# Will this change to a Trainium2 kernel pass its check?

The kernel runs 4 model parts in a row (deberta, fastc, griffin, zamba) on the 8 cores of one Trainium2 chip. It is written with Tile and Bass and kept as a source tree under src/, which a build step joins into one file. The check builds it, runs it in the instruction-level simulator with the race detector on, and compares the outputs with a reference. The source before the change passes.

## The change

~~~diff
--- a/src/common/exchange.py
+++ b/src/common/exchange.py
@@ -15,18 +15,18 @@
     def __init__(self, buf, place, src=None):
         self.buf, self.place, self.src = buf, place, src
 class Window:
-    def __init__(self, kit, dsts, root=None):
-        self.kit, self.dsts, self.root = kit, dsts, root
-        outs = [*dsts.values()] + ([root.buf] if root else [])
+    def __init__(self, kit, dsts, roots=()):
+        self.kit, self.dsts, self.roots = kit, dsts, roots
+        outs = [*dsts.values()] + [root.buf for root in roots]
         self.block = kit.tc.collective(replica_groups=GROUPS, shared_outs=outs, sems=len(outs))
         self.cc = self.block.__enter__()
-        self.sems = dict(zip([*dsts, "root"], self.cc.sems))
+        self.sems = dict(zip([*dsts, *range(len(roots))], self.cc.sems))
     def post(self, name, src, **pattern):
         cc, dst, sem = self.cc, self.dsts[name], self.sems[name]
         inc = cc.remote_dma_broadcast_einops(dst, src, remote_sem=sem, **pattern)
         cc.wait_inc(sem, inc, acquire=[dst])
-    def deliver(self, src):
-        cc, root, sem = self.cc, self.root, self.sems["root"]
+    def deliver(self, src, i=0):
+        cc, root, sem = self.cc, self.roots[i], self.sems[i]
         for arm in self.kit.tc.SwitchCoreId([mybir.EngineType.Pool]):
             rank, pa, mask = route_to_root(arm)
             cc.remote_dma(root.place(rank), src, remote_sem=sem, pid=pa.pnc, routing_id=pa.rid, dma_engine_mask=mask)
--- a/src/common/export.py
+++ b/src/common/export.py
@@ -7,6 +7,10 @@
     buf = k.nc.dram_tensor(f"root_out{index}", [a * 128, CORES * f], BF)[:, :]
     parts = buf.rearrange("(a p) f -> p a f", p=128)
     return Part(buf, lambda r: parts[:, :, r * f : (r + 1) * f])
-def store(k, index, part):
-    k.nc.sync.dma_start(out=k.outs[index][:, :], in_=part.buf, cond=k.rank("sync") < 1)
+def tile(k, index, t, f):
+    buf = k.nc.dram_tensor(f"root_out{index}_{t}", [128, CORES * f], BF)[:, :]
+    return Part(buf, lambda r: buf[:, r * f : (r + 1) * f])
+def store(k, index, part, first=0):
+    n = part.buf.shape[0]
+    k.nc.sync.dma_start(out=k.outs[index][first : first + n, :], in_=part.buf, cond=k.rank("sync") < 1)
 
--- a/src/common/kit.py
+++ b/src/common/kit.py
@@ -27,10 +27,10 @@
     def idle(self, count):
         for _ in range(min(count, len(self.jobs))):
             self.jobs.pop(0)()
-    def open(self, root=None, **dsts):
+    def open(self, *roots, **dsts):
         if self.window:
             self.window.close()
-        self.window = Window(self, dsts, root)
+        self.window = Window(self, dsts, roots)
     def __getitem__(self, name):
         return self.t[name]
 
--- a/src/griffin/plan.py
+++ b/src/griffin/plan.py
@@ -17,7 +17,7 @@
         s("g_x1", 2 * ROW, "g.out", "z.out"), s("g_x1g", HROW, "g.out", "g.mlp", copies=2), s("g_hall", KD * HROW, "g.in", "g.end", copies=2),
         s("g_ss8", 2 * HROW, "g.in", "g.end", copies=2), s("g_got", KD * HROW, "g.in", "z.out", copies=2),
         s("g_t", 2 * HROW, "g.mlp", "g.end", copies=2), s("g_gl", 2 * HROW, "g.mlp", "g.end", copies=2), s("g_glr", 2 * HROW, "g.mlp", "g.end", copies=2),
-        s("g_hid", MH * HROW, "g.mlp", "g.end", copies=2), s("g_part", KD * HROW, "g.down", "z.in", copies=2), s("y2T", ROW, "g.end", "z.out"), s("g_rows", ROW, "z.out", "z.end"),
+        s("g_hid", MH * HROW, "g.mlp", "g.end", copies=2), s("g_part", KD * HROW, "g.down", "z.in", copies=2), s("y2T", ROW, "g.end", "z.out"), s("g_rows", ROW, "z.conv", "z.out"),
     ]
     out += [s("g_" + n, 2 * HROW, "g.gate", "g.scan", copies=2) for n in ("thr", "thi", "keep", "q", "iu")] + [s("g_trail", 2 * HROW, "g.gate", "g.scan", copies=4)]
     out += Columns.spans("g_cols", 25, "d.in", "f.ffn1", "g.end")
--- a/src/schedule.py
+++ b/src/schedule.py
@@ -82,31 +82,34 @@
         k.idle(2)
     export.store(k, 1, y1)
     g_mlp.down(k, 0, g_mlp.hidden(k, 0))
-def gate(k):
-    k.idle(8)
-    z_inproj.gate(k)
 def zamba(k):
-    y2, y3 = export.columns(k, 2, 4, 128), export.columns(k, 3, 2, 256)
+    y2, y3 = export.columns(k, 2, 4, 128), [export.tile(k, 3, t, 256) for t in range(2)]
     hid = g_mlp.hidden(k, 1)
     g_mlp.finish(k, 0)
     z_inproj.gather(k)
     g_mlp.down(k, 1, hid)
     z_inproj.norm_factor(k)
     k.idle(len(k.jobs) - 8)
+    z_output.expect(k, y2)
     z_inproj.project(k)
     z_inproj.residual(k)
     z_inproj.convolution(k)
-    z_output.expect(k, y2)
-    z_ssd.run(k, lambda: gate(k))
+    g_mlp.finish(k, 1)
+    k.window.deliver(g_mlp.rows(k)[:])
+    k.idle(8)
+    z_inproj.gate(k)
+    export.store(k, 2, y2)
+    z_ssd.run(k)
+    z_output.residual_rows(k)
     z_output.squares(k)
-    g_mlp.finish(k, 1)
     z_output.project(k)
-    k.window.deliver(g_mlp.rows(k)[:])
-    export.store(k, 2, y2)
-    k.open(y3)
-    k.window.deliver(z_output.finish(k)[:])
+    z_output.norm_factors(k)
+    k.open(*y3)
+    for t in range(2):
+        k.window.deliver(z_output.finish(k, t)[:], t)
     k.window.close()
-    export.store(k, 3, y3)
+    for t in range(2):
+        export.store(k, 3, y3[t], 128 * t)
 def run(tc, ins, outs):
     k = Kit(tc, ins, outs)
     k.add, k.ds = ALU.add, ds
--- a/src/zamba/inproj.py
+++ b/src/zamba/inproj.py
@@ -22,9 +22,9 @@
     nc, rb, banks = k.nc, k["z_rb"], Banks(k, [0, 1, 2, 3])
     u = k.sb("z_u", [128, TILES, TOKENS + PAD + 1])
     nc.vector.memset(u[:, :, :PAD], 0.0)
+    steps(k, product(k, banks, 2 * CH + 2 * STATE, HEADS), rb)
     for i in range(TILES):
         nc.vector.tensor_tensor(out=u[:, i, PAD : PAD + TOKENS], in0=product(k, banks, CH + i * 128, 128)[:], in1=rb[:], op=ALU.mult)
-    steps(k, product(k, banks, 2 * CH + 2 * STATE, HEADS), rb)
 def gate(k):
     nc, gz, banks = k.nc, k.sb("z_gz", [128, HEADS, TOKENS]), Banks(k, [2, 3])
     for i in range(HEADS):
--- a/src/zamba/output.py
+++ b/src/zamba/output.py
@@ -1,37 +1,43 @@
 from src.common import rms
 from src.common.arena import Banks
 from src.common.kit import ALU, BF, F32
-from src.common.matmul import accumulate
 from src.common.reduce import add_up
-from src.zamba.config import EPS, FT, HEADS, INNER, TOKENS
+from src.zamba.config import D, EPS, HEADS, INNER, TOKENS
+TT, OWN, N = TOKENS // 128, D // 8, 512
+def expect(k, root):
+    k.open(root, got=k.sb("z_got", [128, 8, TT * OWN])[:], ss=k.sb("zo_ss8", [8, TOKENS], F32)[:])
+def residual_rows(k):
+    ps, x = k.ps(6, [128, TT, OWN], BF), k.sb("z_xrows", [128, TT, OWN])
+    for t in range(TT):
+        for j in range(2):
+            k.nc.tensor.transpose(ps[:, t, j * 128 : (j + 1) * 128], k["z_x"][:, j, t * 128 : (t + 1) * 128], k["ident"][:])
+    k.nc.vector.tensor_copy(out=x[:], in_=ps[:])
 def squares(k):
     k.window.post("ss", rms.own_squares(k, "zo", 6, [m[:] for m in k["z_mgs"]])[:], repeat="R p t -> S (R p) t")
 def project(k):
     nc, mo = k.nc, k["z_mo"]
-    banks, part = Banks(k, [0, 1, 2, 3]), k.sb("z_part", [128, FT, TOKENS])
-    for f in range(FT):
-        w = k.stream.get(f"z_wo{f // 8}")
-        ps = banks.take([128, TOKENS], F32)
-        accumulate(nc, ps[:], [(w[:, h, (f % 8) * 128 : (f % 8 + 1) * 128], mo[:, h, :]) for h in range(HEADS)])
-        if f % 2:
-            nc.scalar.copy(out=part[:, f, :], in_=ps[:])
-        else:
-            nc.vector.tensor_copy(out=part[:, f, :], in_=ps[:])
-    k.window.post("got", part[:].rearrange("p f t -> p (f t)"), rearrange="R p (S n) -> S p R n")
-def finish(k):
-    nc, rb = k.nc, rms.spread(k, "zo", 7, k["zo_ss8"], INNER, EPS)
-    red = k.ps(0, [128, 2 * TOKENS], F32)
-    add_up(k, red[:], k["z_got"])
-    t, y3T = k.sb("z_yt", [128, 2, TOKENS], F32), k.sb("y3T", [128, 2, TOKENS])
-    for j in range(2):
-        nc.vector.tensor_tensor(out=t[:, j, :], in0=red[:, j * TOKENS : (j + 1) * TOKENS], in1=rb[:], op=ALU.mult)
-        nc.vector.tensor_tensor(out=y3T[:, j, :], in0=t[:, j, :], in1=k["z_x"][:, j, :], op=ALU.add)
-    ps, out = k.ps(4, [128, 2, 256], BF), k.sb("z_rows", [128, 2, 256])
-    for a in range(2):
-        for j in range(2):
-            nc.tensor.transpose(ps[:, a, j * 128 : (j + 1) * 128], y3T[:, j, a * 128 : (a + 1) * 128], k["ident"][:])
-    nc.vector.tensor_copy(out=out[:], in_=ps[:])
+    banks, part = Banks(k, [0, 1, 2, 3]), k.sb("z_part", [128, 8, TT, OWN])
+    for c in range(D // N):
+        w = k.stream.get(f"z_wo{c // 2}")
+        for t in range(TT):
+            ps = banks.take([128, N], F32)
+            for h in range(HEADS):
+                nc.tensor.matmul(ps[:], lhsT=mo[:, h, t * 128 : (t + 1) * 128], rhs=w[:, h, c % 2 * N : (c % 2 + 1) * N], start=h == 0, stop=h == HEADS - 1)
+            out, src = part[:, 2 * c : 2 * c + 2, t, :], ps[:].rearrange("p (s f) -> p s f", s=2)
+            if t:
+                nc.scalar.copy(out=out, in_=src)
+            else:
+                nc.vector.tensor_copy(out=out, in_=src)
+    k.window.post("got", part[:].rearrange("p s t f -> p (s t f)"), rearrange="R p (S n) -> S p R n")
+def norm_factors(k):
+    ps, r = k.ps(7, [128, TT], F32), k.sb("z_rstd", [128, TT], F32)
+    for t in range(TT):
+        k.nc.tensor.matmul(ps[:, t : t + 1], lhsT=k["zo_ss8"][:, t * 128 : (t + 1) * 128], rhs=k["ones8"][:, 0:1], start=True, stop=True)
+    k.nc.vector.tensor_scalar(out=r[:], in0=ps[:], scalar1=1.0 / INNER, scalar2=EPS, op0=ALU.mult, op1=ALU.add)
+    k.nc.gpsimd.tensor_tensor(out=r[:], in0=r[:], in1=k["neghalf"][:].broadcast_to([128, TT]), op=ALU.pow)
+def finish(k, t):
+    ps, out = k.ps(t, [128, OWN], F32), k.sb("y3", [128, OWN])
+    add_up(k, ps[:], k["z_got"][:, :, t * OWN : (t + 1) * OWN])
+    k.nc.vector.scalar_tensor_tensor(out=out[:], in0=ps[:], scalar=k["z_rstd"][:, t : t + 1], in1=k["z_xrows"][:, t, :], op0=ALU.mult, op1=ALU.add)
     return out
-def expect(k, root):
-    k.open(root, got=k.sb("z_got", [128, 8, 2 * TOKENS])[:], ss=k.sb("zo_ss8", [8, TOKENS], F32)[:])
 
--- a/src/zamba/plan.py
+++ b/src/zamba/plan.py
@@ -8,14 +8,14 @@
 def spans():
     s = Span
     out = [
-        s("z_h", KB * ROW, "g.in", "z.ssd"), s("z_ss8", 2 * ROW, "g.in", "z.proj"), s("z_x", 2 * ROW, "z.proj", "z.end"), s("z_wf", KB * COLS * 2, "g.in", "z.ssd"), s("z_gains", 2 * KB * 256, "f.ffn1", "z.ssd"),
+        s("z_h", KB * ROW, "g.in", "z.ssd"), s("z_ss8", 2 * ROW, "g.in", "z.proj"), s("z_x", 2 * ROW, "z.proj", "z.out"), s("z_wf", KB * COLS * 2, "g.in", "z.ssd"), s("z_gains", 2 * KB * 256, "f.ffn1", "z.ssd"),
         s("z_diag", TAPS * TILES * 256, "f.ffn1", "z.conv"), s("z_mask", 384 * 2, "d.end", "z.ssd"), s("z_sel", HEADS * 512, "d.end", "z.ssd"), s("z_one", 4 * TOKENS, "d.end", "z.ssd"),
         s("z_negA", 4, "f.ffn1", "z.ssd"), s("z_skip", 4 * HEADS, "f.ffn1", "z.ssd"), s("z_skip16", 2 * HEADS, "d.in", "f.ffn1"),
-        s("z_gz", HEADS * ROW, "z.ssd"), s("z_t", 2 * ROW, "z.ssd", copies=3), s("z_u", TILES * (TOKENS + PAD + 1) * 2, "z.proj", "z.conv"),
+        s("z_gz", HEADS * ROW, "z.conv", "z.ssd"), s("z_t", 2 * ROW, "z.conv", copies=3), s("z_u", TILES * (TOKENS + PAD + 1) * 2, "z.proj", "z.conv"),
         s("z_uc", TILES * ROW, "z.conv", "z.ssd"), s("z_dt", 2 * ROW, "z.proj", "z.ssd", copies=3), s("z_run", 64, "z.ssd"),
         s("z_G", 384 * 2, "z.ssd"), s("z_fade", 384 * 2, "z.ssd", copies=4), s("z_link", 384 * 2, "z.ssd", copies=2),
         s("z_vd", 2 * HEADS * 256, "z.ssd"), s("z_mg", 2 * ROW, "z.ssd", copies=8), s("z_mo", HEADS * ROW, "z.ssd", "z.out"),
-        s("z_part", FT * ROW, "z.out"), s("z_got", 16 * ROW, "z.conv", "z.end"), s("zo_ss8", 2 * ROW, "z.conv", "z.end"), s("z_yt", 4 * ROW, "z.end"), s("y3T", 2 * ROW, "z.end"), s("z_rows", 2 * ROW, "z.end"),
+        s("z_part", FT * ROW, "z.out"), s("z_xrows", 2 * ROW, "z.ssd", "z.end"), s("z_rstd", 8, "z.out", "z.end"), s("y3", ROW, "z.end", copies=2), s("z_got", 16 * ROW, "z.proj", "z.end"), s("zo_ss8", 2 * ROW, "z.proj", "z.end"),
     ]
     out += Columns.spans("z_cols", 16 + TAPS * TILES + HEADS + 2, "d.in", "f.ffn1", "z.end")
     return out + rms.spans("z", TOKENS, "g.end", "z.ssd") + rms.spans("zo", TOKENS, "z.ssd", "z.end")
--- a/src/zamba/ssd.py
+++ b/src/zamba/ssd.py
@@ -32,17 +32,16 @@
             nc.scalar.activation(out=fade[:, lo : lo + n], in_=ps[:, lo : lo + n], func=AF.Exp, bias=cols[:, b, h : h + 1], scale=1.0)
         out.append(fade)
     return out
-def run(k, gate):
+def run(k):
     nc, uc = k.nc, k["z_uc"]
     cols = token_columns(k)
     put, get = uc[:, HEADS, :], uc[:, HEADS + 1, :]
-    gate()
     ps, G = k.ps(7, [128, 384], F32), k.sb("z_G", [128, 384])
     for b, lo, n in BLOCKS:
         nc.tensor.matmul(ps[:, lo : lo + n], lhsT=put[:, b * 128 : (b + 1) * 128], rhs=get[:, TOKENS - n :], start=True, stop=True)
     nc.vector.tensor_copy(out=G[:], in_=ps[:])
+    vd = scaled_values(k, cols)
     fade = fades(k, cols)
-    vd = scaled_values(k, cols)
     mixes = Banks(k, [2, 3])
     k.t["z_mgs"], mo = [], k.sb("z_mo", [128, HEADS, TOKENS])
     for h in range(HEADS):
~~~

## Review

The diff moves z_output.expect ahead of z_inproj.project and changes the lifetimes of z_got, zo_ss8, z_gz, z_t, g_rows and z_x, and adds z_xrows. In what order do the phases and windows run in src/schedule.py, and where are phases marked?

~~~text
$ cat -n src/schedule.py | sed -n '1,80p'
1	from contextlib import ExitStack
2	from src.common import consts, export, mlp, warm
3	from src.common.arena import Arena
4	from src.common.kit import AF, ALU, Kit, ds
5	from src.common.stream import Stream
6	from src.deberta import attention as d_attention
7	from src.deberta import inputs as d_inputs
8	from src.deberta import mlp as d_mlp
9	from src.deberta import output as d_output
10	from src.deberta import plan as d_plan
11	from src.deberta import qkv as d_qkv
12	from src.deberta.config import STAGES as D_STAGES
13	from src.fastc import attention as f_attention
14	from src.fastc import conv as f_conv
15	from src.fastc import ffn as f_ffn
16	from src.fastc import inputs as f_inputs
17	from src.fastc import output as f_output
18	from src.fastc import plan as f_plan
19	from src.fastc import qkv as f_qkv
20	from src.fastc import tail as f_tail
21	from src.fastc.config import STAGES as F_STAGES
22	from src.griffin import channels as g_channels
23	from src.griffin import inproj as g_inproj
24	from src.griffin import inputs as g_inputs
25	from src.griffin import mlp as g_mlp
26	from src.griffin import output as g_output
27	from src.griffin import plan as g_plan
28	from src.griffin import recurrent as g_recurrent
29	from src.griffin.config import STAGES as G_STAGES
30	from src.zamba import inproj as z_inproj
31	from src.zamba import inputs as z_inputs
32	from src.zamba import output as z_output
33	from src.zamba import plan as z_plan
34	from src.zamba import ssd as z_ssd
35	from src.zamba.config import STAGES as Z_STAGES
36	STAGES = D_STAGES + F_STAGES + G_STAGES + Z_STAGES
37	def load_inputs(k):
38	    d_inputs.load(k)
39	    f_inputs.load(k)
40	    g_inputs.load(k)
41	    z_inputs.load(k)
42	def deberta(k):
43	    d_inputs.turn_x(k)
44	    d_qkv.first(k)
45	    d_attention.run(k)
46	    f_inputs.patterns(k)
47	    d_output.run(k)
48	    d_mlp.run(k, lambda: f_inputs.build(k))
49	    z_inputs.patterns(k)
50	def build_later_layers(k):
51	    g_inputs.build(k)
52	    z_inputs.build(k)
53	def fastc(k):
54	    y0 = export.rows(k, 0, 96, 768)
55	    f_qkv.expect(k, y0)
56	    f_ffn.first(k, lambda: build_later_layers(k))
57	    f_qkv.run(k)
58	    f_attention.run(k)
59	    export.store(k, 0, y0)
60	    f_output.run(k)
61	    f_conv.run(k)
62	    g_inputs.fold_weights(k)
63	    f_ffn.second(k, lambda: k.idle(4))
64	    g_inproj.expect(k)
65	    f_tail.run(k)
66	def griffin(k):
67	    y1 = export.rows(k, 1, 96, 512)
68	    z_inputs.fold_weights(k)
69	    g_inproj.gather(k)
70	    g_channels.expect(k, y1, **z_inproj.destinations(k))
71	    g_inproj.prepare(k)
72	    k.idle(6)
73	    parts = [g_inproj.project(k, half) for half in range(2)]
74	    k.window.deliver(k["y1"][:])
75	    k.table(AF.Exp)
76	    k.idle(4)
77	    sums = [g_recurrent.gates(k, half, banks) for half, banks in enumerate(((0, 1, 2), (3, 4, 7)))]
78	    for half in range(2):
79	        g_recurrent.scan(k, half, sums[half], *parts[half])
80	    for half in range(2):
~~~

Lines 1-80 gave the order up to griffin and show STAGES as a list joined from four configs, with Arena imported at line 3; they set no phase inside the steps. How does src/common/arena.py turn spans into addresses, and how are copies rotated?

~~~text
$ cat -n src/common/arena.py | sed -n '1,80p'
1	import random
2	from concourse import bass
3	SBUF_BYTES = 192 * 1024
4	BANK_BYTES = 2048
5	BANKS = 8
6	ALIGN = 32
7	TRIES = 400
8	class Span:
9	    def __init__(self, name, nbytes, first, last=None, copies=1):
10	        self.name, self.first, self.last, self.copies = name, first, last or first, copies
11	        self.nbytes = -(-nbytes // ALIGN) * ALIGN
12	def lay_out(spans, stages):
13	    at = {s: i for i, s in enumerate(stages)}
14	    named = {}
15	    for s in spans:
16	        one = named.setdefault(s.name, (s.nbytes, s.copies, []))
17	        assert one[:2] == (s.nbytes, s.copies) and at[s.first] <= at[s.last], s.name
18	        one[2].append((at[s.first], at[s.last]))
19	    def size(item):
20	        return item[1][0] * item[1][1]
21	    def life(item):
22	        return sum(b - a + 1 for a, b in item[1][2])
23	    seed = random.Random(1)
24	    for _ in range(TRIES):
25	        by_size, by_life, noise = seed.uniform(0.5, 2.5), seed.uniform(0, 3), seed.uniform(0, 1)
26	        order = sorted(named.items(), key=lambda x: -(size(x) ** by_size) * life(x) ** by_life * seed.uniform(1 - noise / 2, 1 + noise))
27	        plan, peak = place(order)
28	        if peak <= SBUF_BYTES:
29	            return plan
30	    raise AssertionError("no plan fits")
31	def place(items):
32	    placed, plan = [], {}
33	    for name, (nbytes, copies, lives) in items:
34	        size = nbytes * copies
35	        busy = sorted((o, o + n) for o, n, other in placed if any(x <= b and a <= y for a, b in lives for x, y in other))
36	        off = 0
37	        for lo, hi in busy:
38	            if off + size <= lo:
39	                break
40	            off = max(off, hi)
41	        placed.append((off, size, lives))
42	        plan[name] = (off, nbytes, copies)
43	    return plan, max(o + n for o, n, _ in placed)
44	class Arena:
45	    def __init__(self, tc, stack, spans, stages):
46	        self.plan = lay_out(spans, stages)
47	        self.turn = {}
48	        self.sbuf = stack.enter_context(tc.tile_pool(name="arena", bufs=1))
49	        self.psum = stack.enter_context(tc.tile_pool(name="banks", bufs=1, space=bass.MemoryType.PSUM))
50	    def sb(self, name, shape, dtype):
51	        off, nbytes, copies = self.plan[name]
52	        i = self.turn.get(name, 0)
53	        self.turn[name] = i + 1
54	        return self.sbuf.tile(shape, dtype, name=f"{name}_{i}", tag=f"{name}_{i}", offset=off + nbytes * (i % copies))
55	    def ps(self, bank, shape, dtype):
56	        i = self.turn["bank"] = self.turn.get("bank", 0) + 1
57	        return self.psum.tile(shape, dtype, name=f"ps{i}", tag=f"ps{i}", offset=bank * BANK_BYTES)
58	class Banks:
59	    def __init__(self, kit, banks, width=1):
60	        self.kit, self.banks, self.width, self.i = kit, banks, width, 0
61	    def take(self, shape, dtype):
62	        bank = self.banks[self.i % len(self.banks)]
63	        self.i += 1
64	        return self.kit.ps(bank, shape, dtype)
~~~

Lines 54-57 of arena.py give each tile its own tag at a fixed offset, and line 54 rotates copies by i % copies; these lines do not show what waits. The diff moves steps() ahead of the u loop and moves gate. Which banks, tiles and engines do they use in src/zamba/inproj.py, and what does destinations name?

~~~text
$ cat -n src/zamba/inproj.py | sed -n '1,70p'
1	from src.common import rms
2	from src.common.arena import Banks
3	from src.common.kit import AF, ALU, F32, ds
4	from src.common.matmul import accumulate
5	from src.common.taps import convolve
6	from src.zamba.config import BLOCK, CH, EPS, HEADS, KB, PAD, STATE, TILES, TOKENS
7	def destinations(k):
8	    return {"z_h": k.sb("z_h", [128, KB, TOKENS])[:], "z_ss": k.sb("z_ss8", [8, TOKENS], F32)[:]}
9	def gather(k):
10	    own = k["y2T"][:, :TOKENS]
11	    k.window.post("z_h", own, repeat="R p t -> S p R t")
12	    k.window.post("z_ss", rms.own_squares(k, "z", 7, [own])[:], repeat="R p t -> S (R p) t")
13	def norm_factor(k):
14	    return rms.spread(k, "z", 6, k["z_ss8"], BLOCK, EPS)
15	def residual(k):
16	    k.nc.vector.tensor_copy(out=k.sb("z_x", [128, 2, TOKENS])[:], in_=k["z_h"][:, ds((k.rank("vector") % 4) * 2, 2), :])
17	def product(k, bank, at, n):
18	    ps = bank.take([128, TOKENS], F32)
19	    accumulate(k.nc, ps[:n], [(k["z_wf"][:, f, at : at + n], k["z_h"][:, f, :]) for f in range(KB)])
20	    return ps
21	def project(k):
22	    nc, rb, banks = k.nc, k["z_rb"], Banks(k, [0, 1, 2, 3])
23	    u = k.sb("z_u", [128, TILES, TOKENS + PAD + 1])
24	    nc.vector.memset(u[:, :, :PAD], 0.0)
25	    for i in range(TILES):
26	        nc.vector.tensor_tensor(out=u[:, i, PAD : PAD + TOKENS], in0=product(k, banks, CH + i * 128, 128)[:], in1=rb[:], op=ALU.mult)
27	    steps(k, product(k, banks, 2 * CH + 2 * STATE, HEADS), rb)
28	def gate(k):
29	    nc, gz, banks = k.nc, k.sb("z_gz", [128, HEADS, TOKENS]), Banks(k, [2, 3])
30	    for i in range(HEADS):
31	        t = k.sb("z_t", [128, TOKENS], F32)
32	        nc.vector.tensor_tensor(out=t[:], in0=product(k, banks, i * 128, 128)[:], in1=k["z_rb"][:], op=ALU.mult)
33	        nc.scalar.activation(out=gz[:, i, :], in_=t[:], func=AF.Silu)
34	def steps(k, ps, rb):
35	    nc, cols = k.nc, k["z_cols_"]
36	    dt, da, run = (k.sb("z_dt", [HEADS, TOKENS], F32) for _ in range(3))
37	    nc.vector.tensor_tensor(out=da[:], in0=ps[:HEADS], in1=rb[:HEADS], op=ALU.mult)
38	    nc.scalar.activation(out=dt[:], in_=da[:], func=AF.Softplus, bias=cols.at("dt_bias"), scale=1.0)
39	    nc.vector.tensor_scalar(out=da[:], in0=dt[:], scalar1=k["z_negA"][:], scalar2=None, op0=ALU.mult)
40	    nc.vector.tensor_tensor_scan(out=run[:], data0=k["z_one"][:], data1=da[:], initial=0.0, op0=ALU.mult, op1=ALU.add)
41	    k.t["z_dts"] = (dt, run)
42	def convolution(k):
43	    nc, u, uc = k.nc, k["z_u"], k.sb("z_uc", [128, TILES, TOKENS])
44	    banks = Banks(k, [4, 5])
45	    for i in range(TILES):
46	        ps = banks.take([128, TOKENS], F32)
47	        convolve(k, ps[:], k["z_diag"][:, i], u[:, i], TOKENS)
48	        nc.scalar.activation(out=uc[:, i, :], in_=ps[:], func=AF.Silu)
~~~

The arena lines did not show what a pool tile waits on, and that stays open. The diff swaps fades and scaled_values in run() and drops the gate callback. Which copies of z_t, z_mg, z_dt and which PSUM banks does src/zamba/ssd.py take, and in what order are they read?

~~~text
$ cat -n src/zamba/ssd.py | sed -n '1,80p'
1	from src.common.arena import Banks
2	from src.common.kit import AF, ALU, BF, F32
3	from src.zamba.config import HEADS, HD, TOKENS
4	BLOCKS = ((0, 0, 256), (1, 256, 128))
5	def token_columns(k):
6	    dt, run = k["z_dts"]
7	    ps, cols = k.ps(6, [128, 2, 2 * HEADS], F32), k.sb("z_run", [128, 2, 2 * HEADS], F32)
8	    for b in range(2):
9	        for i, t in enumerate((run, dt)):
10	            k.nc.tensor.transpose(ps[:, b, i * HEADS : (i + 1) * HEADS], t[:, b * 128 : (b + 1) * 128], k["ident32"][:HEADS, :HEADS])
11	    k.nc.vector.tensor_scalar(out=cols[:, :, :HEADS], in0=ps[:, :, :HEADS], scalar1=-1.0, scalar2=None, op0=ALU.mult)
12	    k.nc.vector.tensor_copy(out=cols[:, :, HEADS:], in_=ps[:, :, HEADS:])
13	    return cols
14	def scaled_values(k, cols):
15	    banks, vd = Banks(k, [4, 5]), k.sb("z_vd", [128, 2, HEADS, HD])
16	    for b in range(2):
17	        ps = banks.take([128, HEADS, HD], BF)
18	        for h in range(HEADS):
19	            k.nc.tensor.transpose(ps[:, h, :], k["z_uc"][:, h, b * 128 : (b + 1) * 128], k["ident"][:])
20	        for h in range(HEADS):
21	            k.nc.vector.tensor_scalar(out=vd[:, b, h, :], in0=ps[:, h, :], scalar1=cols[:, b, HEADS + h : HEADS + h + 1], scalar2=None, op0=ALU.mult)
22	    return vd
23	def fades(k, cols):
24	    nc, banks, out = k.nc, Banks(k, [0, 1]), []
25	    run = k["z_dts"][1]
26	    for h in range(HEADS):
27	        ps, fade = banks.take([128, 384], F32), k.sb("z_fade", [128, 384])
28	        for b, lo, n in BLOCKS:
29	            nc.tensor.matmul(ps[:, lo : lo + n], lhsT=k["z_sel"][:, h, :], rhs=run[:, TOKENS - n :], start=b == 0, stop=False, skip_group_check=True)
30	        nc.tensor.matmul(ps[:], lhsT=k["ident"][:], rhs=k["z_mask"][:], start=False, stop=True, skip_group_check=True)
31	        for b, lo, n in BLOCKS:
32	            nc.scalar.activation(out=fade[:, lo : lo + n], in_=ps[:, lo : lo + n], func=AF.Exp, bias=cols[:, b, h : h + 1], scale=1.0)
33	        out.append(fade)
34	    return out
35	def run(k, gate):
36	    nc, uc = k.nc, k["z_uc"]
37	    cols = token_columns(k)
38	    put, get = uc[:, HEADS, :], uc[:, HEADS + 1, :]
39	    gate()
40	    ps, G = k.ps(7, [128, 384], F32), k.sb("z_G", [128, 384])
41	    for b, lo, n in BLOCKS:
42	        nc.tensor.matmul(ps[:, lo : lo + n], lhsT=put[:, b * 128 : (b + 1) * 128], rhs=get[:, TOKENS - n :], start=True, stop=True)
43	    nc.vector.tensor_copy(out=G[:], in_=ps[:])
44	    fade = fades(k, cols)
45	    vd = scaled_values(k, cols)
46	    mixes = Banks(k, [2, 3])
47	    k.t["z_mgs"], mo = [], k.sb("z_mo", [128, HEADS, TOKENS])
48	    for h in range(HEADS):
49	        link = k.sb("z_link", [128, 384])
50	        nc.vector.tensor_tensor(out=link[:], in0=fade[h][:], in1=G[:], op=ALU.mult)
51	        ps = mixes.take([128, TOKENS], F32)
52	        for b, lo, n in BLOCKS:
53	            nc.tensor.matmul(ps[:, TOKENS - n :], lhsT=vd[:, b, h, :], rhs=link[:, lo : lo + n], start=b == 0, stop=b == 1)
54	        t, mg = k.sb("z_mg", [128, TOKENS], F32), k.sb("z_mg", [128, TOKENS], F32)
55	        nc.vector.scalar_tensor_tensor(out=t[:], in0=uc[:, h, :], scalar=k["z_skip"][:, h : h + 1], in1=ps[:], op0=ALU.mult, op1=ALU.add)
56	        nc.vector.tensor_tensor(out=mg[:], in0=t[:], in1=k["z_gz"][:, h, :], op=ALU.mult)
57	        nc.scalar.activation(out=mo[:, h, :], in_=mg[:], func=AF.Copy, scale=k["z_cols_"].at("g_o", h))
58	        k["z_mgs"].append(mg)
~~~

inproj.py 15-41 and ssd.py 35-58 showed their banks and tiles: z_t in gate, z_dt in steps, two z_mg per head, no z_x in ssd. Kit.open now takes *roots, and window users change. Which callers pass a root, and where are stages, ones8 and neghalf named in src?

~~~text
$ grep -rnE 'k\.open\(|\.expect\(|STAGES =|ones8|neghalf|HEADS[,=]|TOKENS.*=|MOVE|"y2T"|\.finish\(' src
src/griffin/config.py:1:TOKENS, D, BLOCK, WIDTH, FF = 512, 1024, 512, 1280, 3072
src/griffin/config.py:10:STAGES = ["g.in", "g.proj", "g.gate", "g.scan", "g.out", "g.mlp", "g.down", "g.end"]
src/griffin/inproj.py:9:    k.open(h=k.sb("g_h", [128, KB, 768])[:], x=k.sb("g_x", [128, 768])[:])
src/griffin/mlp.py:38:    y2T = k["y2T"] if half else k.sb("y2T", [128, TOKENS])
src/griffin/mlp.py:45:        k.nc.tensor.transpose(ps[:, a, :], k["y2T"][:, a * 128 : (a + 1) * 128], k["ident"][:])
src/griffin/plan.py:15:        s("g_side", HROW, "g.proj", "g.scan", copies=4), s("g_u", (TOKENS + PAD) * 2, "g.in", "g.proj", copies=2), s("g_uc", HROW, "g.proj", "g.scan", copies=4),
src/griffin/plan.py:20:        s("g_hid", MH * HROW, "g.mlp", "g.end", copies=2), s("g_part", KD * HROW, "g.down", "z.in", copies=2), s("y2T", ROW, "g.end", "z.out"), s("g_rows", ROW, "z.out", "z.end"),
src/griffin/channels.py:11:    k.open(root, **names, **more)
src/deberta/config.py:1:TOKENS, D, FF, HEADS, HD = 768, 768, 3072, 12, 64
src/deberta/config.py:9:STAGES = ["d.in", "d.qkv", "d.attn", "d.out", "d.mlp", "d.end"]
src/deberta/plan.py:13:        Span("d_kT", TOKENS * 2, "d.qkv", "d.attn", copies=2), Span("d_qT", Q * 2, "d.qkv", "d.attn", copies=2),
src/deberta/attention.py:11:    k.open(mix=k.sb("d_mixr", [128, 2, 8, OWN])[:])
src/schedule.py:36:STAGES = D_STAGES + F_STAGES + G_STAGES + Z_STAGES
src/schedule.py:55:    f_qkv.expect(k, y0)
src/schedule.py:64:    g_inproj.expect(k)
src/schedule.py:70:    g_channels.expect(k, y1, **z_inproj.destinations(k))
src/schedule.py:91:    g_mlp.finish(k, 0)
src/schedule.py:99:    z_output.expect(k, y2)
src/schedule.py:102:    g_mlp.finish(k, 1)
src/schedule.py:106:    k.open(y3)
src/schedule.py:107:    k.window.deliver(z_output.finish(k)[:])
src/common/kit.py:24:        self.nc.scalar.activation(out=self.sb("spare", [128, 1], F32)[:], in_=self["neghalf"][:], func=func)
src/common/rms.py:19:    k.nc.tensor.matmul(ps[:], lhsT=k["ones8"][:], rhs=every[:], start=True, stop=True)
src/common/consts.py:5:    return [Span("ident", 256, first, last), Span("ident32", 512, first, last), Span("ones", 256, first, last), Span("neghalf", 4, first, last), Span("spare", 4, first, last), Span("ones8", 512, first, last), Span("tick", 64, first, last, copies=2), Span("pick", 4 * 104 * 2, first, last)] + [Span
src/common/consts.py:17:    nc.gpsimd.memset(k.sb("neghalf", [128, 1], F32)[:], -0.5)
src/common/consts.py:18:    nc.gpsimd.memset(k.sb("ones8", [8, 128], F32)[:], 1.0)
src/common/norms.py:11:    nc.gpsimd.tensor_tensor(out=r[:n], in0=r[:n], in1=k["neghalf"][:n], op=ALU.pow)
src/fastc/config.py:1:TOKENS, D, FF, HEADS, HD = 768, 512, 2048, 8, 64
src/fastc/config.py:6:STAGES = ["f.ffn1", "f.qkv", "f.attn", "f.out", "f.conv", "f.ffn2", "f.end"]
src/fastc/qkv.py:9:    k.open(root, hall=k.sb("f_hall", [128, KD, TOKENS])[:], edges=every[:, :], mix=k.sb("f_mixr", [64, 8, WIN])[:])
src/zamba/config.py:1:TOKENS, D, BLOCK, INNER, STATE = 256, 2048, 1024, 4096, 128
src/zamba/config.py:2:HEADS, HD = 4, 128
src/zamba/config.py:10:STAGES = ["z.in", "z.proj", "z.conv", "z.ssd", "z.out", "z.end"]
src/zamba/output.py:6:from src.zamba.config import EPS, FT, HEADS, INNER, TOKENS
src/zamba/output.py:27:        nc.vector.tensor_tensor(out=t[:, j, :], in0=red[:, j * TOKENS : (j + 1) * TOKENS], in1=rb[:], op=ALU.mult)
src/zamba/output.py:36:    k.open(root, got=k.sb("z_got", [128, 8, 2 * TOKENS])[:], ss=k.sb("zo_ss8", [8, TOKENS], F32)[:])
src/zamba/inproj.py:6:from src.zamba.config import BLOCK, CH, EPS, HEADS, KB, PAD, STATE, TILES, TOKENS
src/zamba/inproj.py:10:    own = k["y2T"][:, :TOKENS]
src/zamba/inproj.py:16:    k.nc.vector.tensor_copy(out=k.sb("z_x", [128, 2, TOKENS])[:], in_=k["z_h"][:, ds((k.rank("vector") % 4) * 2, 2), :])
src/zamba/inproj.py:26:        nc.vector.tensor_tensor(out=u[:, i, PAD : PAD + TOKENS], in0=product(k, banks, CH + i * 128, 128)[:], in1=rb[:], op=ALU.mult)
(58 lines in all)
~~~

The ssd.py lines did show the order cols, gate, G, fades, vd, and did not show who waits. Window posts and delivers with a semaphore per destination. In src/common/exchange.py, which lines wait on arrivals and close the window?

~~~text
$ cat -n src/common/exchange.py | sed -n '1,60p'
1	from concourse import mybir
2	from concourse.libnrt import PhysicalAddress, get_dma_mask_from_physical, logical_to_physical_core_id
3	CORES = 8
4	GROUPS = [list(range(CORES))]
5	ROOT_ENGINES = 4
6	def route_to_root(arm):
7	    rank = arm.logical % CORES
8	    root = logical_to_physical_core_id(arm.logical - rank, arm.node_id_4, trn_type="TRN2")
9	    free = get_dma_mask_from_physical(arm.pa.phys, root)
10	    usable = [e for e in range(16) if free >> e & 1]
11	    first = rank * ROOT_ENGINES
12	    mask = sum(1 << usable[(first + i) % len(usable)] for i in range(ROOT_ENGINES))
13	    return rank, PhysicalAddress.from_phys(root), mask
14	class Part:
15	    def __init__(self, buf, place, src=None):
16	        self.buf, self.place, self.src = buf, place, src
17	class Window:
18	    def __init__(self, kit, dsts, root=None):
19	        self.kit, self.dsts, self.root = kit, dsts, root
20	        outs = [*dsts.values()] + ([root.buf] if root else [])
21	        self.block = kit.tc.collective(replica_groups=GROUPS, shared_outs=outs, sems=len(outs))
22	        self.cc = self.block.__enter__()
23	        self.sems = dict(zip([*dsts, "root"], self.cc.sems))
24	    def post(self, name, src, **pattern):
25	        cc, dst, sem = self.cc, self.dsts[name], self.sems[name]
26	        inc = cc.remote_dma_broadcast_einops(dst, src, remote_sem=sem, **pattern)
27	        cc.wait_inc(sem, inc, acquire=[dst])
28	    def deliver(self, src):
29	        cc, root, sem = self.cc, self.root, self.sems["root"]
30	        for arm in self.kit.tc.SwitchCoreId([mybir.EngineType.Pool]):
31	            rank, pa, mask = route_to_root(arm)
32	            cc.remote_dma(root.place(rank), src, remote_sem=sem, pid=pa.pnc, routing_id=pa.rid, dma_engine_mask=mask)
33	            if rank == 0:
34	                cc.wait_inc(sem, CORES * ROOT_ENGINES, acquire=[root.buf])
35	    def close(self):
36	        self.block.__exit__(None, None, None)
~~~

The earlier lines left open what releases an old tile and which griffin tiles are live when z_got opens early. In src/griffin/mlp.py, which tiles and banks do down, finish and rows take and read, now that finish(k, 1) and rows run before the gate?

~~~text
$ cat -n src/griffin/mlp.py | sed -n '1,75p'
1	from src.common import rms
2	from src.common.arena import Banks
3	from src.common.kit import AF, ALU, BF, F32
4	from src.common.matmul import accumulate
5	from src.common.reduce import add_up
6	from src.griffin.config import D, EPS, HALF, HID, KD, MH, TOKENS
7	def hidden(k, half):
8	    nc, w, hall, ss8 = k.nc, k.stream.get("g_gu"), k[f"g_hall{half}"], k[f"g_ss{half}"]
9	    banks = Banks(k, [0, 1, 2, 3])
10	    hid = k.sb("g_hid", [128, MH, HALF])
11	    def product(at):
12	        ps = banks.take([128, HALF], F32)
13	        accumulate(nc, ps[:], [(w[:, f, at : at + 128], hall[:, f, :]) for f in range(KD)])
14	        return ps
15	    rb = None
16	    for m in range(MH):
17	        gate, up = product(m * 128), product(HID + m * 128)
18	        rb = rb or rms.spread(k, "g", 7, ss8, D, EPS)
19	        t, gl, glr = (k.sb(name, [128, HALF], F32) for name in ("g_t", "g_gl", "g_glr"))
20	        nc.vector.tensor_tensor(out=t[:], in0=gate[:], in1=rb[:], op=ALU.mult)
21	        nc.scalar.activation(out=gl[:], in_=t[:], func=AF.Gelu_apprx_tanh)
22	        nc.gpsimd.tensor_tensor(out=glr[:], in0=gl[:], in1=rb[:], op=ALU.mult)
23	        nc.vector.tensor_tensor(out=hid[:, m, :], in0=up[:], in1=glr[:], op=ALU.mult)
24	    return hid
25	def down(k, half, hid):
26	    nc, w = k.nc, k.stream.get("g_down")
27	    banks, part = Banks(k, [4, 5, 6, 7]), k.sb("g_part", [128, KD, HALF])
28	    for f in range(KD):
29	        ps = banks.take([128, HALF], F32)
30	        accumulate(nc, ps[:], [(w[:, m, f * 128 : (f + 1) * 128], hid[:, m, :]) for m in range(MH)])
31	        if f % 2:
32	            nc.scalar.copy(out=part[:, f, :], in_=ps[:])
33	        else:
34	            nc.vector.tensor_copy(out=part[:, f, :], in_=ps[:])
35	    k.window.post(f"got{half}", part[:], rearrange="R p S t -> S p R t")
36	def finish(k, half):
37	    here = slice(half * HALF, (half + 1) * HALF)
38	    y2T = k["y2T"] if half else k.sb("y2T", [128, TOKENS])
39	    ps = k.ps(3, [128, HALF], F32)
40	    add_up(k, ps[:], k[f"g_got{half}"])
41	    k.nc.vector.tensor_tensor(out=y2T[:, here], in0=ps[:], in1=k["g_x1"][:, here], op=ALU.add)
42	def rows(k):
43	    ps, out = k.ps(6, [128, 4, 128], BF), k.sb("g_rows", [128, 4, 128])
44	    for a in range(4):
45	        k.nc.tensor.transpose(ps[:, a, :], k["y2T"][:, a * 128 : (a + 1) * 128], k["ident"][:])
46	    k.nc.vector.tensor_copy(out=out[:], in_=ps[:])
47	    return out
~~~

mlp.py 26-47 takes banks 4-7 in down, 3 in finish, 6 in rows; exchange.py 27 and 34 acquire each destination, and the grep gave the stage lists and fp32 ones8. What sizes and lifetimes in src/zamba/plan.py might make z_got, live from z.proj, share bytes with a tile that is still to be used?

~~~text
$ cat -n src/zamba/plan.py | sed -n '1,30p'
1	from src.common import rms
2	from src.common.arena import Span
3	from src.common.columns import Columns, row, rows_of
4	from src.common.kit import ds
5	from src.common.stream import Load
6	from src.zamba.config import CH, COLS, FT, HEADS, INNER, KB, PAD, STATE, TAPS, TILES, TOKENS
7	ROW = TOKENS * 2
8	def spans():
9	    s = Span
10	    out = [
11	        s("z_h", KB * ROW, "g.in", "z.ssd"), s("z_ss8", 2 * ROW, "g.in", "z.proj"), s("z_x", 2 * ROW, "z.proj", "z.end"), s("z_wf", KB * COLS * 2, "g.in", "z.ssd"), s("z_gains", 2 * KB * 256, "f.ffn1", "z.ssd"),
12	        s("z_diag", TAPS * TILES * 256, "f.ffn1", "z.conv"), s("z_mask", 384 * 2, "d.end", "z.ssd"), s("z_sel", HEADS * 512, "d.end", "z.ssd"), s("z_one", 4 * TOKENS, "d.end", "z.ssd"),
13	        s("z_negA", 4, "f.ffn1", "z.ssd"), s("z_skip", 4 * HEADS, "f.ffn1", "z.ssd"), s("z_skip16", 2 * HEADS, "d.in", "f.ffn1"),
14	        s("z_gz", HEADS * ROW, "z.ssd"), s("z_t", 2 * ROW, "z.ssd", copies=3), s("z_u", TILES * (TOKENS + PAD + 1) * 2, "z.proj", "z.conv"),
15	        s("z_uc", TILES * ROW, "z.conv", "z.ssd"), s("z_dt", 2 * ROW, "z.proj", "z.ssd", copies=3), s("z_run", 64, "z.ssd"),
16	        s("z_G", 384 * 2, "z.ssd"), s("z_fade", 384 * 2, "z.ssd", copies=4), s("z_link", 384 * 2, "z.ssd", copies=2),
17	        s("z_vd", 2 * HEADS * 256, "z.ssd"), s("z_mg", 2 * ROW, "z.ssd", copies=8), s("z_mo", HEADS * ROW, "z.ssd", "z.out"),
18	        s("z_part", FT * ROW, "z.out"), s("z_got", 16 * ROW, "z.conv", "z.end"), s("zo_ss8", 2 * ROW, "z.conv", "z.end"), s("z_yt", 4 * ROW, "z.end"), s("y3T", 2 * ROW, "z.end"), s("z_rows", 2 * ROW, "z.end"),
19	    ]
20	    out += Columns.spans("z_cols", 16 + TAPS * TILES + HEADS + 2, "d.in", "f.ffn1", "z.end")
21	    return out + rms.spans("z", TOKENS, "g.end", "z.ssd") + rms.spans("zo", TOKENS, "z.ssd", "z.end")
22	def columns(k):
23	    def v(name):
24	        return k.ins["zamba_" + name]
25	    group = (k.rank("sync") // 4) * STATE
26	    at = [k.rank("sync") * CH + i * 128 for i in range(HEADS)] + [group + INNER, group + INNER + 2 * STATE]
27	    entries = [("g_a", rows_of(v("g_a")))] + [(f"taps{i}", [(0, v("taps")[:, ds(c, 128)])]) for i, c in enumerate(at)]
28	    return Columns("z_cols", entries + [("g_o", rows_of(v("g_o"))), ("dt_bias", row(v("dt_bias"))), ("a_log", row(v("a_log")))])
29	def loads(k):
30	    every = slice(None)
~~~

The early opening of z_got also meets the eight jobs that run after the convolution. Which code across src fills jobs, issues stream loads, places spans that reach a z stage, adds up partial sums or computes the rms tiles?

~~~text
$ grep -rnE 'jobs|^class Stream|def get|dma_start\(|"z\.(in|proj|conv|ssd|out|end)"|def add_up|def spans|def own_squares|COLS =|KB, |TILES|lambda: k\.(idle|stream)' src
src/griffin/config.py:5:KB, KR, KD = BLOCK // 128, WIDTH // 128, D // 128
src/griffin/inproj.py:7:from src.griffin.config import BLOCK, EPS, EXT, HALF, KB, MAIN, OWN, PAD, TOKENS
src/griffin/inproj.py:9:    k.open(h=k.sb("g_h", [128, KB, 768])[:], x=k.sb("g_x", [128, 768])[:])
src/griffin/inproj.py:17:    ynT, y1T = k.sb("g_ynT", [128, KB, OWN]), k.sb("g_y1T", [128, 2, KB, OWN])
src/griffin/inproj.py:19:    norms.turn(k, banks, yn[:], KB, lambda f, ps: nc.vector.tensor_copy(out=ynT[:, f, :], in_=ps))
src/griffin/inproj.py:21:    norms.turn(k, banks, y1[:], KB, lambda f, ps: nc.vector.tensor_copy(out=y1T[:, 0, f, :], in_=ps))
src/griffin/inputs.py:2:from src.common.fold import gains, jobs
src/griffin/inputs.py:5:from src.griffin.config import CH, EXT, KB, MAIN, TAPS
src/griffin/inputs.py:15:    gains(k, "g_gains", 2 * KB, lambda i: cols.at("g_a", i))
src/griffin/inputs.py:25:    wf = k.sb("g_wf", [128, KB, 2 * CH])
src/griffin/inputs.py:26:    k.later(*jobs(k, wf, lambda: k.stream.get("g_yu"), "g_gains", KB))
src/griffin/plan.py:5:from src.griffin.config import BLOCK, CH, D, HALF, HID, KB, KD, KR, MAIN, MH, OWN, PAD, PART, TAPS, TOKENS
src/griffin/plan.py:8:def spans():
src/griffin/plan.py:17:        s("g_x1", 2 * ROW, "g.out", "z.out"), s("g_x1g", HROW, "g.out", "g.mlp", copies=2), s("g_hall", KD * HROW, "g.in", "g.end", copies=2),
src/griffin/plan.py:18:        s("g_ss8", 2 * HROW, "g.in", "g.end", copies=2), s("g_got", KD * HROW, "g.in", "z.out", copies=2),
src/griffin/plan.py:20:        s("g_hid", MH * HROW, "g.mlp", "g.end", copies=2), s("g_part", KD * HROW, "g.down", "z.in", copies=2), s("y2T", ROW, "g.end", "z.out"), s("g_rows", ROW, "z.out", "z.end"),
src/griffin/plan.py:59:        Load("g_down", [128, MH, D], [((every, every, every), tiles("w_mdown"))], "f.qkv", "z.in"),
src/deberta/inputs.py:13:        queue.dma_start(out=band[:, h, :], in_=src)
src/deberta/inputs.py:20:        nc.sync.dma_start(out=xs[:, a : a + 2, :], in_=rows[:, a : a + 2, :])
src/deberta/inputs.py:29:    third.dma_start(out=own[:], in_=x[ds(k.rank("sync") * OWN, OWN), :])
src/deberta/plan.py:9:def spans():
src/deberta/attention.py:9:    jobs = qkv.rest(k, 6)
src/deberta/attention.py:29:    softmax.run(k, units, Banks(k, [0, 2], 2), Banks(k, [4, 5]), jobs, 2)
src/schedule.py:63:    f_ffn.second(k, lambda: k.idle(4))
src/schedule.py:95:    k.idle(len(k.jobs) - 8)
src/common/warm.py:4:def spans(first, last):
src/common/reduce.py:3:def add_up(k, ps, got):
src/common/kit.py:11:        self.ranks, self.jobs = {}, []
src/common/kit.py:25:    def later(self, *jobs):
src/common/kit.py:26:        self.jobs += jobs
src/common/kit.py:28:        for _ in range(min(count, len(self.jobs))):
src/common/kit.py:29:            self.jobs.pop(0)()
src/common/export.py:11:    k.nc.sync.dma_start(out=k.outs[index][:, :], in_=part.buf, cond=k.rank("sync") < 1)
src/common/stream.py:21:class Stream:
src/common/stream.py:28:            self.kit.nc.sync.dma_start(out=tick[:, : after.shape[-1]], in_=after)
src/common/stream.py:38:                k.nc.sync.dma_start(out=tile[where], in_=src).then_inc(sem, DMA_DONE)
src/common/stream.py:39:    def get(self, name):
src/common/mlp.py:6:TILES = CHUNK // 128
src/common/mlp.py:7:def spans(first, last):
src/common/mlp.py:13:    chunks, acts = b.n_m // TILES, {}
(99 lines in all)
~~~

zamba/plan.py 18 puts z_got at z.conv before the change, and schedule.py 95 leaves eight jobs; grep led to common/fold.py and Load stages such as griffin/plan.py 59. Which stages do the raw weight loads of zamba hold, and may a raw slot share bytes with z_got while jobs still read it?

~~~text
$ cat -n src/zamba/plan.py | sed -n '29,60p'
29	def loads(k):
30	    every = slice(None)
31	    def tiles(name):
32	        return k.ins["zamba_" + name].rearrange("(k p) n -> p k n", p=128)
33	    z, u, wo, group = tiles("w_z"), tiles("w_u"), tiles("w_o"), (k.rank("sync") // 4) * STATE
34	    pg = [((every, every, slice(i * STATE, (i + 1) * STATE)), u[:, :, ds(group + INNER + 2 * i * STATE, STATE)]) for i in range(2)]
35	    out = [
36	        Load("z_v", [128, 2 * KB, CH], [((every,) * 3, u[:, :, ds(k.rank("sync") * CH, CH)])], "f.out", "z.in"),
37	        Load("z_z", [128, 2 * KB, CH], [((every,) * 3, z)], "f.out", "z.ssd"),
38	        Load("z_pg", [128, 2 * KB, 2 * STATE], pg, "f.out", "z.in"), Load("z_dtw", [128, 2 * KB, HEADS], [((every,) * 3, tiles("w_dt"))], "f.out", "z.in"),
39	    ]
40	    return out + [Load(f"z_wo{i}", [128, HEADS, 1024], [((every,) * 3, wo[:, :, i * 1024 : (i + 1) * 1024])], "f.conv", "z.out") for i in range(2)]
~~~

The grep pointed to stream.py 21-39 for the queue that fills the raw loads. How does src/common/stream.py allocate a load, what does it wait for on the sync queue, and can the earlier export.store on that queue block it?

~~~text
$ cat -n src/common/stream.py | sed -n '1,60p'
1	from src.common.arena import Span
2	from src.common.kit import BF
3	SEMAPHORES = 16
4	PIECE_BYTES = 2048
5	DMA_DONE = 16
6	class Load:
7	    def __init__(self, name, shape, pieces, when, until):
8	        self.name, self.shape, self.when, self.until, self.nbytes = name, shape, when, until, 2
9	        for d in shape[1:]:
10	            self.nbytes *= d
11	        self.pieces = [p for piece in pieces for p in split(*piece)]
12	    def span(self):
13	        return Span("w_" + self.name, self.nbytes, self.when, self.until)
14	def split(where, src):
15	    tiles = src.shape[1]
16	    step = max(1, PIECE_BYTES // (2 * src.shape[2]))
17	    first = where[1].start or 0
18	    for lo in range(0, tiles, step):
19	        hi = min(tiles, lo + step)
20	        yield (where[0], slice(first + lo, first + hi), *where[2:]), src[:, lo:hi, :]
21	class Stream:
22	    def __init__(self, kit, loads):
23	        self.kit, self.loads, self.tiles, self.turn = kit, list(loads), {}, 0
24	        self.sems = [kit.tc.alloc_semaphore(f"ring{i}") for i in range(SEMAPHORES)]
25	    def advance(self, stage, after=None, count=99):
26	        if after is not None:
27	            tick = self.kit.sb("tick", [1, 16], after.dtype)
28	            self.kit.nc.sync.dma_start(out=tick[:, : after.shape[-1]], in_=after)
29	        while self.loads and self.loads[0].when == stage and count:
30	            self.start(self.loads.pop(0))
31	            count -= 1
32	    def start(self, load):
33	        k, sem = self.kit, self.sems[self.turn % SEMAPHORES]
34	        self.turn += 1
35	        tile = self.tiles[load.name] = k.sb("w_" + load.name, load.shape, BF)
36	        with k.tc.tile_critical(name="load_" + load.name, done={(sem, DMA_DONE * len(load.pieces)): [tile]}):
37	            for where, src in load.pieces:
38	                k.nc.sync.dma_start(out=tile[where], in_=src).then_inc(sem, DMA_DONE)
39	    def get(self, name):
40	        return self.tiles[name]
~~~

The listings so far named fold jobs, rms tiles and add_up without their bodies. What do the bodies in src/common do: which tiles do the eight late jobs read, and which operands do add_up and own_squares take?

~~~text
$ grep -rnE '(fold|reduce|rms)\.py|^def (jobs|gains|add_up|spread|own_squares|spans|fold_weights|build|one)|wf|matmul\(|got\[|k\.sb\(f?"\{?(tag|n|name)|return \[' src/common
src/common/warm.py:4:def spans(first, last):
src/common/warm.py:5:    return [Span("zeros", 2 * N, first, last)]
src/common/warm.py:6:def build(k):
src/common/warm.py:12:        k.nc.tensor.matmul(ps, lhsT=k["ident"][:], rhs=k["zeros"][:], start=True, stop=True)
src/common/reduce.py:3:def add_up(k, ps, got):
src/common/reduce.py:4:    accumulate(k.nc, ps, [(k["ident"][:], got[:, r, :]) for r in range(CORES)])
src/common/mlp.py:7:def spans(first, last):
src/common/mlp.py:8:    return [Span("mlp_act", 2 * CHUNK, first, last, copies=3)]
src/common/mlp.py:27:        k.nc.tensor.matmul(ps[:n], lhsT=hT[:, kt, :], rhs=b.up(kt, c), start=False, stop=kt == b.n_k - 1)
src/common/rms.py:3:def spans(prefix, n, first, last):
src/common/rms.py:4:    return [Span(f"{prefix}_sq", 2 * n, first, last, copies=2), Span(f"{prefix}_ss", 4 * n, first, last), 
src/common/rms.py:6:def own_squares(k, prefix, bank, tiles):
src/common/rms.py:12:        k.nc.tensor.matmul(ps[:1], lhsT=k["ones"][:, 0:1], rhs=sq[:], start=i == 0, stop=i == len(tiles) - 1)
src/common/rms.py:16:def spread(k, prefix, bank, every, count, eps):
src/common/rms.py:19:    k.nc.tensor.matmul(ps[:], lhsT=k["ones8"][:], rhs=every[:], start=True, stop=True)
src/common/consts.py:4:def spans(first, last):
src/common/consts.py:5:    return [Span("ident", 256, first, last), Span("ident32", 512, first, last), Span("ones", 256, first, last), Span("neghalf", 4, first, last), Span("spare", 4, first, last), Span("ones8", 512, first, last), Span("tick", 64, first, last, copies=2), Span("pick", 4 * 104 * 2, first, last)] + [Span
src/common/consts.py:9:def build(k):
src/common/consts.py:17:    nc.gpsimd.memset(k.sb("neghalf", [128, 1], F32)[:], -0.5)
src/common/vectors.py:4:def spans(prefix, sizes, first, last):
src/common/vectors.py:5:    return [Span(f"{prefix}_{name}", 2 * n, first, last) for name, n in sizes.items()]
src/common/vectors.py:6:def spread(k, name, row, n, bank):
src/common/vectors.py:34:        k.nc.tensor.matmul(ps[:, lo:hi], lhsT=k["pick"][:, q, :n], rhs=tile[:, at + lo : at + hi], start=start, stop=stop)
src/common/columns.py:14:        return [Span(name + "_rows", 256, build_first, build_last), Span(name, 4 * n, build_first, last)]
src/common/columns.py:38:    return [(0, ap.rearrange("(r w) -> r w", w=width))]
src/common/fold.py:4:def gains(k, name, n, col):
src/common/fold.py:7:def jobs(k, out, raw, diag, n_k):
src/common/fold.py:12:            k.nc.tensor.matmul(ps[:, :n], lhsT=k[diag][:, part, :], rhs=w[:, part, :], start=i == 0, stop=i == 1)
src/common/fold.py:17:    return [lambda kt=kt: one(kt) for kt in range(n_k)]
src/common/taps.py:8:        k.nc.tensor.matmul(ps, lhsT=diag[:, j, :], rhs=padded[:, j : j + n], start=j == 0, stop=j == taps - 1)
src/common/matmul.py:7:        nc.tensor.matmul(out, lhsT=lhsT, rhs=rhs, start=i == 0, stop=i == last)
src/common/matmul.py:21:            k.nc.tensor.matmul(ps[:, lo:hi], lhsT=stay(kt), rhs=weight(kt)[:, lo:hi], start=kt == 0 and not rows, stop=kt == n_k - 1)
src/common/softmax.py:7:def spans(first, last, queries):
src/common/softmax.py:8:    return [
src/common/softmax.py:38:        k.nc.tensor.matmul(ps[:, lo:hi], lhsT=q, rhs=key[:, lo:hi], start=True, stop=True)
src/common/softmax.py:63:        k.nc.tensor.matmul(ps, lhsT=values(kt), rhs=pT[:, kt, :], start=kt == 0, stop=kt == KT - 1)
src/common/norms.py:6:def spans(first, last):
src/common/norms.py:7:    return [Span("ln_stats", 48, first, last, copies=2), Span("ln_mv", 8, first, last, copies=2), Span("ln_rstd", 4, first, last, copies=2)]
~~~

zamba/plan.py 36-38 ends z_v, z_pg and z_dtw at z.in and keeps z_z to z.ssd, so the new z_got at z.proj meets no finished slot still read. stream.py 32-38 shows sync loads; fold.py 17 gives one job per kt; reduce.py 4 sums ranks. Pool release rules and all uses of Window.root were not seen. Does the check pass?

## Verdict

1. The change opens the zamba window before project, delivers y2 in it before the gate, makes the output projection token-major and delivers y3 as two tiles.
2. Shared bytes: arena.py 35 separates tiles whose stages overlap. z_got moves to z.proj; z_v, z_pg and z_dtw end at z.in, z_z lives to z.ssd, g_got and g_x1 to z.out. z_gz is widened to start at z.conv, z_t moves from z.ssd to z.conv, and g_rows now lives from z.conv to z.out. z_x ends at z.out; residual_rows reads it before that. What the pool waits on was not read, so this remains partly open.
3. Banks: gate uses 2 and 3, finish 3, rows 6, token_columns 6, G 7; each take follows its predecessor's reads in program order.
4. Semaphores: Window takes one per output; the y3 tiles have separate ones. exchange.py 27 and 34 acquire each destination.
5. Order: the y2 delivery needs the got1 posts, which every core makes in down before it. The sync store of y2 waits on nothing later.
6. Values: z_part is [s, t, f], 16 * 512 bytes, cut by rank as z_got [R, t, f]; reduce.py 4 sums R. ones8 and zo_ss8 are both fp32; the factor is per token.
7. The early window and its shared bytes weigh most. The lines read show no cycle or overlap. Pool release, exact memory peak and other users of Window.root stay open and weigh less; likely it passes.

Forecast: passes.

## The check

~~~text
tile_stack_deberta_fastc_griffin_zamba.py: 50 modules, 1722 lines
Relative error of output 0 in the simulator: 3.490e-03
Relative error of output 1 in the simulator: 4.742e-03
Relative error of output 2 in the simulator: 7.241e-03
Relative error of output 3 in the simulator: 8.332e-03
1 passed
~~~

## What the pass rests on

The check answered that the changed kernel passes, with errors of 3.5e-03 to 8.3e-03. The gate and the idle(8) before it moved together in src/schedule.py, after project. Which jobs does src/zamba/inputs.py queue, and in what order: are the last eight those that write the gate columns of z_wf?

~~~text
$ cat -n src/zamba/inputs.py | sed -n '1,60p'
1	from src.common.bundle import Bundle
2	from src.common.fold import gains, jobs
3	from src.common.kit import AF, ALU, F32
4	from src.common.taps import diagonals
5	from src.zamba.config import CH, COLS, HEADS, KB, STATE, TAPS, TILES, TOKENS
6	from src.zamba.plan import columns
7	FAR = -1.0e30
8	def load(k):
9	    k.t["z_cols_"] = cols = columns(k)
10	    small = Bundle(k, "z_small")
11	    cols.load(k, small)
12	    small.dma_start(out=k.sb("z_skip16", [128, HEADS])[:], in_=k.ins["zamba_skip"].partition_broadcast(128))
13	    small.start()
14	def patterns(k):
15	    nc = k.nc
16	    mask = k.sb("z_mask", [128, 384])
17	    nc.gpsimd.memset(mask[:], 0.0)
18	    for lo, n in ((0, 256), (256, 128)):
19	        nc.gpsimd.affine_select(out=mask[:, lo : lo + n], in_=mask[:, lo : lo + n], pattern=[[1, n]], compare_op=ALU.is_ge, fill=FAR, base=0, channel_multiplier=-1)
20	    sel = k.sb("z_sel", [HEADS, HEADS, 128], F32)
21	    nc.gpsimd.memset(sel[:], 1.0)
22	    nc.gpsimd.affine_select(out=sel[:], in_=sel[:], pattern=[[-1, HEADS], [0, 128]], compare_op=ALU.is_equal, fill=0.0, base=0, channel_multiplier=1)
23	    nc.gpsimd.memset(k.sb("z_one", [HEADS, TOKENS], F32)[:], 1.0)
24	def build(k):
25	    nc, cols = k.nc, k["z_cols_"]
26	    cols.build(k, 1)
27	    nc.vector.tensor_copy(out=k.sb("z_skip", [128, HEADS], F32)[:], in_=k["z_skip16"][:])
28	    gains(k, "z_gains", 2 * KB, lambda i: cols.at("g_a", i))
29	    diag = k.sb("z_diag", [128, TILES, TAPS, 128])
30	    for i in range(TILES):
31	        diagonals(k, diag[:, i], 128, lambda j: cols.at(f"taps{i}", j))
32	    neg = k.sb("z_negA", [HEADS, 1], F32)
33	    nc.scalar.activation(out=neg[:], in_=cols.at("a_log"), func=AF.Exp)
34	    nc.vector.tensor_scalar(out=neg[:], in0=neg[:], scalar1=-1.0, scalar2=None, op0=ALU.mult)
35	def fold_weights(k):
36	    wf = k.sb("z_wf", [128, KB, COLS])
37	    for name, at, n in (("z_v", CH, CH), ("z_pg", 2 * CH, 2 * STATE), ("z_dtw", 2 * CH + 2 * STATE, HEADS), ("z_z", 0, CH)):
38	        out = wf[:, :, at : at + n]
39	        k.later(*jobs(k, out, lambda name=name: k.stream.get(name), "z_gains", KB))
~~~

A pass does not show whether the jobs order carries it. The grep had pointed to src/common/fold.py 7-17 for the job body. Which bytes of the output tile does one job write, and which bank does it use?

~~~text
$ cat -n src/common/fold.py | sed -n '1,20p'
1	from src.common.kit import BF, F32
2	from src.common.taps import diagonals
3	BANKS = (5, 6)
4	def gains(k, name, n, col):
5	    diag = k.sb(name, [128, n, 128], BF)
6	    diagonals(k, diag[:], 128, col)
7	def jobs(k, out, raw, diag, n_k):
8	    def one(kt):
9	        w, n = raw(), out.shape[2]
10	        ps = k.ps(BANKS[kt % 2], [128, 512], F32)
11	        for i, part in enumerate((kt, n_k + kt)):
12	            k.nc.tensor.matmul(ps[:, :n], lhsT=k[diag][:, part, :], rhs=w[:, part, :], start=i == 0, stop=i == 1)
13	        if kt % 2:
14	            k.nc.scalar.copy(out=out[:, kt, :], in_=ps[:, :n])
15	        else:
16	            k.nc.vector.tensor_copy(out=out[:, kt, :], in_=ps[:, :n])
17	    return [lambda kt=kt: one(kt) for kt in range(n_k)]
~~~

The lines before did not show whether the eight remaining jobs are all of those still queued when zamba starts. Where across src are jobs queued with k.later and drained with k.idle?

~~~text
$ grep -rnE 'k\.later\(|k\.idle\(|z_gz|sems\[|window\.root' src
src/griffin/inputs.py:26:    k.later(*jobs(k, wf, lambda: k.stream.get("g_yu"), "g_gains", KB))
src/schedule.py:63:    f_ffn.second(k, lambda: k.idle(4))
src/schedule.py:72:    k.idle(6)
src/schedule.py:76:    k.idle(4)
src/schedule.py:82:        k.idle(2)
src/schedule.py:92:    k.idle(len(k.jobs) - 8)
src/schedule.py:99:    k.idle(8)
src/common/stream.py:33:        k, sem = self.kit, self.sems[self.turn % SEMAPHORES]
src/common/exchange.py:25:        cc, dst, sem = self.cc, self.dsts[name], self.sems[name]
src/common/exchange.py:29:        cc, root, sem = self.cc, self.roots[i], self.sems[i]
src/zamba/inproj.py:29:    nc, gz, banks = k.nc, k.sb("z_gz", [128, HEADS, TOKENS]), Banks(k, [2, 3])
src/zamba/inputs.py:39:        k.later(*jobs(k, out, lambda name=name: k.stream.get(name), "z_gains", KB))
src/zamba/plan.py:14:        s("z_gz", HEADS * ROW, "z.conv", "z.ssd"), s("z_t", 2 * ROW, "z.conv", copies=3), s("z_u", TILES * (TOKENS + PAD + 1) * 2, "z.proj", "z.conv"),
src/zamba/ssd.py:55:        nc.vector.tensor_tensor(out=mg[:], in0=t[:], in1=k["z_gz"][:, h, :], op=ALU.mult)
~~~

The lines answered it: zamba/inputs.py 37-39 queues z_z last, fold.py 17 gives eight jobs per name, and schedule.py 92 leaves eight, which line 99 drains just ahead of the moved gate. The grep printed no use of window.root. If gate goes first, how does the check report its reads of z_wf?

The last eight fold jobs write columns 0 to 511 of z_wf (zamba/inputs.py 37, z_z at 0). The changed schedule.py runs them at line 99 and then gate, whose product calls read those columns. With gate issued first, its matmuls should take bytes of z_wf that nothing has written through that tile, so the simulator should report a bad read; the fold results then come too late for z_gz.

~~~diff
--- a/src/schedule.py
+++ b/src/schedule.py
@@ -96,8 +96,8 @@
     z_inproj.convolution(k)
     g_mlp.finish(k, 1)
     k.window.deliver(g_mlp.rows(k)[:])
+    z_inproj.gate(k)
     k.idle(8)
-    z_inproj.gate(k)
     export.store(k, 2, y2)
     z_ssd.run(k)
     z_output.residual_rows(k)
~~~

Bad read: the simulator should stop at the gate's matmul in matmul.py line 7, with a message that z_wf is uninitialized or potentially conflicting with an older tensor in those bytes; likely no race and no deadlock is reported.

~~~text
tile_stack_deberta_fastc_griffin_zamba.py: 50 modules, 1722 lines
E   concourse.bass_interp.WorkerFailure: Worker process crashed during simulation: 3 (exit code 1), 4 (exit code 1), 7 (exit code 1), 8 (exit code 1)
E   Worker 3 raised RuntimeError: Attempt to read data for sbuf tensor z_wf_0_2750 (id: 244) accessed memory that's potentially conflicting with
E     - f_rows1_0_225 (debug: Some(OpDebugInfo(OpDebugInfoData { op_name: None, tensorizer_id: None, filename: Some("tile_stack_deberta_fastc_griffin_zamba.py"), lineno: Some(109), bass_funcname: Some("common_arena__Arena.sb"), kernel_name: Some("test_tile_stack_deberta_fastc_griffin_zamba:timed_kernel"), 
E    [len(self.mem_ids) = 383]
E   caused by RuntimeError: in instruction I-8301: OpDebugInfo(OpDebugInfoData { op_name: None, tensorizer_id: None, filename: Some("tile_stack_deberta_fastc_griffin_zamba.py"), lineno: Some(313), bass_funcname: Some("common_matmul__accumulate"), kernel_name: Some("test_tile_stack_deberta_fastc_griffin_zamba:timed_kernel"), 
E   (The other workers' errors are in this exception's `raised`, and on stderr.)
1 failed
~~~

## Why

The changed kernel passed, with all four outputs compared. One part of that rests on issue order in src/schedule.py: k.idle(8) at line 99 issues the last eight fold jobs, which write the z_z columns, 0 to 511, of z_wf, and z_inproj.gate then reads those columns. With these two lines swapped, worker 3 stopped in common_matmul__accumulate: its read of z_wf_0_2750 was potentially conflicting with f_rows1_0_225. The runs do not isolate the earlier window for z_got, the two-tile delivery of y3, the changed spans or the token-major projection. In these runs the kernel passed with the z_z folds issued ahead of the gate, as in the source before the change, and failed with the gate issued ahead of them.

Read before the verdict: src/schedule.py:1-80, src/common/arena.py:1-80, src/zamba/inproj.py:1-70, src/zamba/ssd.py:1-80, src/common/exchange.py:1-60, src/griffin/mlp.py:1-75, src/zamba/plan.py:1-30, src/zamba/plan.py:29-60, src/common/stream.py:1-60.
